# Will this change to a Trainium2 kernel pass its check?

The kernel runs 3 model parts in a row (beit, dsv2, gptneo) on the 8 cores of one Trainium2 chip. It is written with Tile and Bass and kept as a source tree under src/, which a build step joins into one file. The check builds it, runs it in the instruction-level simulator with the race detector on, and compares the outputs with a reference. The source before the change passes.

## The change

~~~diff
--- a/src/beit/stages.py
+++ b/src/beit/stages.py
@@ -67,7 +67,8 @@
         dsv2.fold_query(k)
         done = {}
         with tc.tile_critical(name="beit_out", done=done):
-            k.load(done, "beit.wup", "dsv2.wg1", stream.behind(nc, s, done, t.mixT))
+            stream.behind(nc, t.mixr[:])
+            k.load(done, "beit.wup", "beit.wdn")
             warm(nc, arena, c, 6, 10)
             at = out_proj.project(nc, arena, c, t, s)
             warm(nc, arena, c, 6, 12)
@@ -85,7 +86,8 @@
         done = {}
         with tc.tile_critical(name="beit_mlp", done=done):
             nc.scalar.preload_act_table_set("gelu_apprx_tanh_and_others")
-            k.load(done, "dsv2.sg1", "dsv2.sg1", stream.behind(nc, s, done, t.hs3))
+            stream.behind(nc, t.hall0[:])
+            k.load(done, "dsv2.sg1", "dsv2.sg1")
             warm(nc, arena, c, 6, 1)
             at = mlp.up(nc, arena, c, t, s)
             done[(s.pe, at[0])] = [t.wup[:], *[x[:] for x in mlp.landing(t)]]
--- a/src/common/exchange.py
+++ b/src/common/exchange.py
@@ -9,13 +9,14 @@
 def scatter(cc, n, dst, src, pattern="R p S c -> S p R c"):
     inc = cc.remote_dma_broadcast_einops(dst, src, remote_sem=cc.sems[n], rearrange=pattern)
     cc.wait_inc(cc.sems[n], inc, acquire=[dst])
-def to_root(tc, cc, n, dst, src):
+def to_root(tc, cc, *sends):
     for arm in tc.SwitchCoreId([mybir.EngineType.Pool], n=128):
         rank = arm.logical % CORES
-        if rank:
-            peer = get_cc_xor_peer_info(arm.logical, rank)
-            cc.remote_dma(dst[:, rank, :], src, remote_sem=cc.sems[n], pid=peer.peer_pid, routing_id=peer.peer_routing_id,
-                          dma_engine_mask=peer.peer_dma_mask)
-        else:
-            cc.wait_inc(cc.sems[n], AT_ROOT, acquire=[dst])
+        for n, dst, src in sends:
+            if rank:
+                peer = get_cc_xor_peer_info(arm.logical, rank)
+                cc.remote_dma(dst[:, rank, :], src, remote_sem=cc.sems[n], pid=peer.peer_pid, routing_id=peer.peer_routing_id,
+                              dma_engine_mask=peer.peer_dma_mask)
+            else:
+                cc.wait_inc(cc.sems[n], AT_ROOT, acquire=[dst])
 
--- a/src/common/order.py
+++ b/src/common/order.py
@@ -1,12 +1,12 @@
 ORDER = (
     "beit.x0", "beit.x1", "beit.x2", "beit.x3", "beit.wq", "beit.wk", "beit.wv", "beit.hank0", "beit.hank1",
     "beit.wo", "beit.bor", "beit.lsr", "dsv2.cos", "dsv2.sin", "dsv2.grow", "dsv2.lift", "dsv2.wqr", "dsv2.wg0",
-    "beit.wup", "beit.wdn", "dsv2.wg1",
+    "beit.wup", "beit.wdn",
     "dsv2.sg1",
     "gptneo.k0", "gptneo.k1", "dsv2.wo", "dsv2.su1",
-    "dsv2.wg2", "dsv2.wu0",
-    "dsv2.wu1", "dsv2.wu2", "dsv2.wd0", "dsv2.wd1", "dsv2.wd3", "dsv2.ws0", "dsv2.ws1", "dsv2.ws2",
-    "gptneo.wq", "gptneo.wk", "gptneo.wv", "gptneo.v0", "gptneo.v1", "gptneo.wo0", "gptneo.wo1",
+    "dsv2.wu0", "dsv2.wg1", "dsv2.wu1", "dsv2.wg2", "dsv2.wu2", "dsv2.wd0", "dsv2.wd1", "dsv2.wd3", "dsv2.ws0", "dsv2.ws1", "dsv2.ws2",
+    "gptneo.wq", "gptneo.wk", "gptneo.wv",
+    "gptneo.v0", "gptneo.v1", "gptneo.wo0", "gptneo.wo1",
 )
 BESIDE, SHORT = ("gptneo.wo0", "gptneo.wo1"), 1024
 NUMBER = {name: n for n, name in enumerate(ORDER)}
--- a/src/common/stream.py
+++ b/src/common/stream.py
@@ -14,11 +14,8 @@
 def landed(engine, s, *names):
     for name in names:
         engine.wait_ge(s.ring[NUMBER[name] % RING], 16 * (NUMBER[name] // RING + 1))
-def behind(nc, s, done, x, at=0):
-    nc.sync.clobber_nop([nc.sync.lower_ap(x[:])])
-    nc.sync.nop().then_inc(s.sp, 1)
-    done[(s.sp, at + 1)] = [x[:]]
-    return at + 1
+def behind(nc, x):
+    nc.sync.keepalive_nop([nc.sync.lower_ap(x)])
 def own(nc, s, done, pairs, tensor, at):
     for dst, src in pairs:
         nc.sync.dma_start(dst, src).then_inc(s.own, 16)
--- a/src/dsv2/stages.py
+++ b/src/dsv2/stages.py
@@ -53,7 +53,6 @@
     with tc.collective(replica_groups=EVERY, shared_outs=[x[:] for x in (*hidden.landed(t), t.ssall)], sems=4) as cc:
         done = {}
         with tc.tile_critical(name="dsv2_out", done=done):
-            k.load(done, "dsv2.wg2", "dsv2.wu0", stream.behind(nc, s, done, t.mixs1))
             warm(nc, arena, c, 5, 2)
             at = out_proj.run(nc, arena, c, t, s)
             done.update({(s.dve, 2): [t.xgs0[:]], (s.dve, 3): [t.xgs1[:]], (s.dve, 6): [t.xgs2[:]], (s.dve, 7): [t.x2T[:]], (s.act, 4): [t.x2T[:]]})
@@ -69,11 +68,12 @@
     nc.gpsimd.memset(k.g.oall[:], 0.0)
     done, h = {}, Counts(s)
     with tc.tile_critical(name="dsv2_up", done=done):
-        sp = k.load(done, "dsv2.wu1", "dsv2.wd3", stream.behind(nc, s, done, t.xgs2))
+        stream.behind(nc, t.x0[:])
+        sp = k.load(done, "dsv2.wu0", "dsv2.wd3")
         warm(nc, arena, c, 7, 3)
         of = hidden.Experts(nc, arena, c, t, s, h, k.slots).run()
         nc.sync.wait_ge(*of["selected", 15])
-        k.load(done, "dsv2.ws0", "gptneo.wo1", sp)
+        k.load(done, "dsv2.ws0", "gptneo.wv", sp)
         finish(done, of["product", TILES[5], 1], t.wg, t.wu, t.xs)
         finish(done, of["spread",], t.comb, t.hid6, *[arena.banks[i] for i in (6, 7)])
         finish(done, of["selected", 15], t.xr)
@@ -100,6 +100,8 @@
 def rows(k, a):
     s, t, h, done = k.s, k.d, Counts(k.s), {}
     with k.tc.tile_critical(name=f"dsv2_rows{a}", done=done):
+        if a == 0:
+            k.load(done, "gptneo.v0", "gptneo.wo1")
         tile = out_sums.Rows(k.nc, k.arena, t, k, h, a)
         tile.fill()
         for q in range(4):
@@ -111,18 +113,20 @@
     scatter(cc, 1 + n, landed(t)[n][:], src[:] if n > 1 else src[:].rearrange("p (s c) -> p s c", s=8))
 def landed(t):
     return t.yall0, t.yall1, t.yall2, t.yall3
-def sent(k, cc, n):
+def part(k, n):
     t = k.d
     own, out = (t.y1n0, t.y1n1, t.y1n2, t.y1n3)[n], (t.y1all0, t.y1all1, t.y1all2, t.y1all3)[n]
-    to_root(k.tc, cc, 5 + n, out[:], own[:])
-    rows = k.outs[1][min(n, 2) * 128:(min(n, 2) + 1) * 128, :]
-    rows = rows.rearrange("p (r c) -> p r c", r=8)[:, :, (0, 0, 0, 128)[n]:(256, 256, 128, 256)[n]]
-    k.out((rows[:, 0, :], own[:]), (rows[:, 1:8, :], out[:, 1:8, :]))
-def last_sum(k, cc):
+    rows = k.outs[1][min(n, 2) * 128:(min(n, 2) + 1) * 128, :].rearrange("p (r c) -> p r c", r=8)
+    return (5 + n, out[:], own[:]), rows[:, :, (0, 0, 0, 128)[n]:(256, 256, 128, 256)[n]]
+def sent(k, cc, parts, *more):
+    every = [part(k, n) for n in parts]
+    to_root(k.tc, cc, *more, *(send for send, _ in every))
+    k.out(*((rows[:, 0, :], own) for (_, _, own), rows in every), *((rows[:, 1:8, :], out[:, 1:8, :]) for (_, out, _), rows in every))
+def last_sums(k):
     nc, arena, c, s, t, h, done = k.nc, k.arena, k.c, k.s, k.d, Counts(k.s), {}
-    with k.tc.tile_critical(name="dsv2_sum3", done=done):
-        total.add_up_on_pe(nc, arena, c, t, h, 3, 2)
+    with k.tc.tile_critical(name="dsv2_sums", done=done):
+        for n, (part, own) in enumerate(((t.yall1, t.y1n1), (t.yall2, t.y1n2), (t.yall3, t.y1n3))):
+            finish(done, total.add_up_on_pe(nc, arena, c, t, h, 1 + n, n), part, own, arena.banks[n])
         seeded = gptneo.seed(k)
-        settle(done, s, h.last(), [t.yall3, t.x2n, t.y1n3, *seeded, c.eye, arena.banks[2]])
-    sent(k, cc, 3)
+        settle(done, s, h.last(), [t.x2n, *seeded, c.eye])
 
--- a/src/gptneo/stages.py
+++ b/src/gptneo/stages.py
@@ -1,9 +1,8 @@
 from src.beit.finish import row_tiles
 from src.common.counts import Counts, finish
-from src.common.exchange import to_root
 from src.common.sems import settle
 from src.dsv2.down import Rows
-from src.dsv2.finish import add_up, add_up_on_pe
+from src.dsv2.finish import add_up
 from src.gptneo import attention as mix
 from src.gptneo import norm, out_proj, qkv, weights
 def keys(k):
@@ -55,20 +54,18 @@
         settle(done, s, h.last(), [d.y16all, d.comb, d.comb1, d.ysc, d.ys1, d.hid6, d.wd, t.xT, t.cen, t.hg, t.sq, t.wq, t.wk, t.wv,
                                    c.eye, c.ones, c.cols_a, c.cols_b, c.eps5])
 def attend(k):
-    nc, arena, c, s, t, d, h, done = k.nc, k.arena, k.c, k.s, k.g, k.d, Counts(k.s), {}
+    nc, arena, c, s, t, h, done = k.nc, k.arena, k.c, k.s, k.g, Counts(k.s), {}
     with k.tc.tile_critical(name="gptneo_mix", done=done):
         of_sc = mix.scores(nc, arena, c, t, h)
         of_p, of_diag = mix.softmax(nc, arena, c, t, h, of_sc)
-        finish(done, add_up_on_pe(nc, arena, c, d, h, 1, 0), d.yall1, d.y1n1, arena.banks[0])
-        finish(done, add_up_on_pe(nc, arena, c, d, h, 2, 1), d.yall2, d.y1n2, arena.banks[1])
         of_mix = mix.mix(nc, arena, c, t, h, s, of_p, of_diag)
         of_os = out_proj.share(nc, arena, t, h, s, of_mix)
         finish(done, of_os, t.os)
-        settle(done, s, h.last(), [t.qb, t.prod, t.kp, t.sT, t.small, t.pe, t.p, t.diag, t.pT, t.vp, t.vn, t.mix, t.wo, d.x2n,
+        settle(done, s, h.last(), [t.qb, t.prod, t.kp, t.sT, t.small, t.pe, t.p, t.diag, t.pT, t.vp, t.vn, t.mix, t.wo,
                                    c.eye, c.eye32, c.ones32, *[arena.banks[i] for i in (4, 5, 6, 7)]])
-def sent(k, cc):
+def shares(k):
     t = k.g
-    to_root(k.tc, cc, 9, t.oall[:], t.os[:].rearrange("p t j -> p (t j)"))
+    return 9, t.oall[:], t.os[:].rearrange("p t j -> p (t j)")
 def seed(k):
     out_proj.seed(k.nc, k.arena, k.c, k.g)
     return [k.g.xb, k.c.eye32, k.arena.banks[6], k.arena.banks[7]]
--- a/src/schedule.py
+++ b/src/schedule.py
@@ -41,13 +41,11 @@
         dsv2.spread(k, cc, 1)
         gptneo.begin(k)
         dsv2.spread(k, cc, 2)
-        dsv2.sent(k, cc, 0)
+        dsv2.spread(k, cc, 3)
         beit.output(k)
         gptneo.attend(k)
-        dsv2.spread(k, cc, 3)
-        dsv2.sent(k, cc, 1)
-        gptneo.sent(k, cc)
-        dsv2.sent(k, cc, 2)
-        dsv2.last_sum(k, cc)
+        dsv2.sent(k, cc, (0,), gptneo.shares(k))
+        dsv2.last_sums(k)
+        dsv2.sent(k, cc, (1, 2, 3))
         gptneo.output(k)
 
~~~

## Review

The diff drops the s.sp count from stream.behind and replaces its clobber_nop by a keepalive_nop, reorders ORDER, and lets k.load skip a start count. The diff shows how landed uses the ring, but not how k.load does. This look at src/common/stream.py, named in the diff, asks what load waits for on the ring before it issues a DMA and which semaphore each name then gets.

~~~text
$ cat -n src/common/stream.py | sed -n '1,60p'
1	from src.common.order import BESIDE, NUMBER, ORDER, SHORT
2	from src.common.sems import RING
3	def issue(nc, s, loads, done, first, last, at=0):
4	    numbers = range(NUMBER[first], NUMBER[last] + 1)
5	    for i, n in enumerate(numbers):
6	        dst, src, tensor = loads[ORDER[n]]
7	        cap = {"max_dma_last_dim": SHORT} if ORDER[n] in BESIDE else {}
8	        if n >= RING:
9	            nc.sync.wait_ge(s.ring[n % RING], 16 * (n // RING))
10	        nc.sync.dma_start(dst, src, **cap).then_inc(s.ring[n % RING], 16)
11	        nc.sync.nop().then_inc(s.sp, 1)
12	        done[(s.sp, at + i + 1)] = [tensor[:]]
13	    return at + len(numbers)
14	def landed(engine, s, *names):
15	    for name in names:
16	        engine.wait_ge(s.ring[NUMBER[name] % RING], 16 * (NUMBER[name] // RING + 1))
17	def behind(nc, s, done, x, at=0):
18	    nc.sync.clobber_nop([nc.sync.lower_ap(x[:])])
19	    nc.sync.nop().then_inc(s.sp, 1)
20	    done[(s.sp, at + 1)] = [x[:]]
21	    return at + 1
22	def own(nc, s, done, pairs, tensor, at):
23	    for dst, src in pairs:
24	        nc.sync.dma_start(dst, src).then_inc(s.own, 16)
25	    nc.sync.nop().then_inc(s.sp, 1)
26	    done[(s.sp, at + 1)] = [tensor[:]]
27	    return at + 1
~~~

It answered: line 9 waits for the earlier load on the same ring slot, line 11 bumps s.sp, and landed derives its slot from NUMBER. Renumbering thus matters wherever a ring number or an s.sp count is fixed. This grep, following load, landed, behind and RING from those lines, asks which places load each range, wait on each name, or fix RING and s.sp.

~~~text
$ grep -rnE 'k\.load\(|landed\(|behind\(|RING|s\.sp\b|\.issue\(|issue\(|def load' src
src/gptneo/attention.py:3:from src.common.sems import RING
src/gptneo/attention.py:29:        nc.tensor.wait_ge(s.ring[load % RING], 16 * (load // RING + 1))
src/gptneo/weights.py:4:    landed(nc.tensor, s, f"gptneo.k{head}")
src/gptneo/out_proj.py:10:    landed(nc.tensor, s, "gptneo.wo0", "gptneo.wo1")
src/gptneo/loads.py:3:def loads(t, ins):
src/gptneo/qkv.py:4:from src.common.sems import RING
src/gptneo/qkv.py:10:    nc.tensor.wait_ge(s.ring[load % RING], 16 * (load // RING + 1))
src/schedule.py:23:    def load(self, done, first, last, at=0):
src/schedule.py:24:        return stream.issue(self.nc, self.s, self.loads, done, first, last, at)
src/common/stream.py:2:from src.common.sems import RING
src/common/stream.py:3:def issue(nc, s, loads, done, first, last, at=0):
src/common/stream.py:8:        if n >= RING:
src/common/stream.py:9:            nc.sync.wait_ge(s.ring[n % RING], 16 * (n // RING))
src/common/stream.py:10:        nc.sync.dma_start(dst, src, **cap).then_inc(s.ring[n % RING], 16)
src/common/stream.py:11:        nc.sync.nop().then_inc(s.sp, 1)
src/common/stream.py:12:        done[(s.sp, at + i + 1)] = [tensor[:]]
src/common/stream.py:14:def landed(engine, s, *names):
src/common/stream.py:16:        engine.wait_ge(s.ring[NUMBER[name] % RING], 16 * (NUMBER[name] // RING + 1))
src/common/stream.py:17:def behind(nc, s, done, x, at=0):
src/common/stream.py:19:    nc.sync.nop().then_inc(s.sp, 1)
src/common/stream.py:20:    done[(s.sp, at + 1)] = [x[:]]
src/common/stream.py:25:    nc.sync.nop().then_inc(s.sp, 1)
src/common/stream.py:26:    done[(s.sp, at + 1)] = [tensor[:]]
src/common/consts.py:48:def load_columns(nc, c, s, ins):
src/common/consts.py:54:def load_first(nc, c, s, ins):
src/common/sems.py:1:RING = 24
src/common/sems.py:9:        self.ring = [tc.alloc_semaphore(f"ring{i}") for i in range(RING)]
src/beit/stages.py:18:        k.load(done, "beit.x0", "beit.hank1")
src/beit/stages.py:21:        nc.sync.nop().then_inc(s.sp, 1)
src/beit/stages.py:23:        done.update({(s.sp, 10): [c.rows_a[:], c.rows_b[:]], (s.act, 1): [c.first[:]]})
src/beit/stages.py:50:        sp = k.load(done, "beit.wo", "beit.wo")
src/beit/stages.py:52:        k.load(done, "beit.bor", "dsv2.wg0", sp)
src/beit/stages.py:70:            k.load(done, "beit.wup", "dsv2.wg1", stream.behind(nc, s, done, t.mixT))
src/beit/stages.py:88:            k.load(done, "dsv2.sg1", "dsv2.sg1", stream.behind(nc, s, done, t.hs3))
src/beit/norm_in.py:5:from src.common.sems import RING
src/beit/norm_in.py:14:    nc.vector.wait_ge(s.ring[load % RING], 16 * (load // RING + 1))
src/beit/norm_in.py:24:        nc.scalar.wait_ge(s.ring[load % RING], 16 * (load // RING + 1))
src/beit/mlp.py:5:from src.common.sems import RING
src/beit/mlp.py:13:    nc.tensor.wait_ge(s.ring[load % RING], 16 * (load // RING + 1))
src/beit/mlp.py:33:    nc.tensor.wait_ge(s.ring[load % RING], 16 * (load // RING + 1))
(73 lines in all)
~~~

It answered in part: RING is 24 in src/common/sems.py, and line 24 of src/schedule.py passes at with a default of 0, but the list stopped before src/dsv2. Following k.load, landed and the edited wg1, wg2, wu0 names, this grep asks where src/dsv2 loads, waits on and consumes its weight names.

~~~text
$ grep -rnE 'k\.load\(|landed\(|ring\[|NUMBER|sync\.|keepalive|"dsv2\.w|\.wg[0-9]?\b|\.wu[0-9]?\b|add_up_on_pe|mixs1|xgs2' src/dsv2
src/dsv2/stages.py:18:            nc.sync.wait_ge(s.pe, 5)
src/dsv2/stages.py:19:            k.load(done, "gptneo.k0", "dsv2.su1")
src/dsv2/stages.py:53:    with tc.collective(replica_groups=EVERY, shared_outs=[x[:] for x in (*hidden.landed(t), t.ssall)], sems=4) as cc:
src/dsv2/stages.py:56:            k.load(done, "dsv2.wg2", "dsv2.wu0", stream.behind(nc, s, done, t.mixs1))
src/dsv2/stages.py:59:            done.update({(s.dve, 2): [t.xgs0[:]], (s.dve, 3): [t.xgs1[:]], (s.dve, 6): [t.xgs2[:]], (s.dve, 7): [t.x2T[:]], (s.act, 4): [t.x2T[:]]})
src/dsv2/stages.py:62:        for n, (dst, src) in enumerate(zip(hidden.landed(t), out_proj.sent(t))):
src/dsv2/stages.py:72:        sp = k.load(done, "dsv2.wu1", "dsv2.wd3", stream.behind(nc, s, done, t.xgs2))
src/dsv2/stages.py:75:        nc.sync.wait_ge(*of["selected", 15])
src/dsv2/stages.py:76:        k.load(done, "dsv2.ws0", "gptneo.wo1", sp)
src/dsv2/stages.py:77:        finish(done, of["product", TILES[5], 1], t.wg, t.wu, t.xs)
src/dsv2/stages.py:82:        settle(done, s, h.last(), [*hidden.landed(t), t.ssall, t.rstc, t.sel, t.sils, t.hids, t.sil,
src/dsv2/stages.py:87:    land = [*landed(t), t.y16all, t.y1all0, t.y1all1, t.y1all2, t.y1all3, g.oall]
src/dsv2/stages.py:111:    scatter(cc, 1 + n, landed(t)[n][:], src[:] if n > 1 else src[:].rearrange("p (s c) -> p s c", s=8))
src/dsv2/stages.py:112:def landed(t):
src/dsv2/stages.py:124:        total.add_up_on_pe(nc, arena, c, t, h, 3, 2)
src/dsv2/down.py:50:    landed(nc.tensor, s, "dsv2.wd0", "dsv2.wd1")
src/dsv2/down.py:54:    landed(nc.tensor, s, "dsv2.wd3", "dsv2.ws0", "dsv2.ws1", "dsv2.ws2")
src/dsv2/experts.py:10:def landed(t):
src/dsv2/experts.py:15:    return t.x2[:, :, m, :] if a == 2 else landed(t)[m][:, :, 0, a * 128:a * 128 + 128]
src/dsv2/experts.py:31:            for n, w in enumerate((t.wg, t.wu)):
src/dsv2/experts.py:93:        return self.nc.tensor.matmul(out.shape_from_register(self.three), (t.wg, t.wu)[n][:, k, j * 128:j * 128 + 128],
src/dsv2/routing.py:10:    landed(nc.tensor, s, "dsv2.grow")
src/dsv2/plan.py:3:    "dsv2.wqr": ("raw", 0, [128, 16, 384], BF16),
src/dsv2/plan.py:4:    "dsv2.wkv": ("raw", 12288, [128, 8, 576], BF16),
src/dsv2/plan.py:5:    "dsv2.wkvo": ("raw", 21504, [128, 2, 576], BF16),
src/dsv2/plan.py:6:    "dsv2.wkvs": ("raw", 23808, [128, 576], BF16),
src/dsv2/plan.py:7:    "dsv2.wqc": ("attn", 0, [128, 8, 512], BF16),
src/dsv2/plan.py:9:    "dsv2.wo": ("attn", 21504, [128, 16, 256], BF16),
src/dsv2/plan.py:10:    "dsv2.wg": ("gate", 0, [128, 16, 880], BF16),
src/dsv2/plan.py:11:    "dsv2.wu": ("up", 0, [128, 16, 880], BF16),
src/dsv2/plan.py:12:    "dsv2.wd": ("down", 0, [128, 7, 2048], BF16),
src/dsv2/plan.py:58:    "dsv2.mixs1": ("act", 5888, [128, 384], BF16),
src/dsv2/plan.py:64:    "dsv2.xgs2": ("early", 36352, [128, 2, 128], BF16),
src/dsv2/lift.py:1:from src.common.order import NUMBER
src/dsv2/lift.py:7:    load = NUMBER["dsv2.lift"]
src/dsv2/lift.py:8:    nc.tensor.wait_ge(s.ring[load % RING], 16 * (load // RING + 1))
src/dsv2/finish.py:20:def add_up_on_pe(nc, arena, c, t, h, n, bank):
src/dsv2/attention.py:28:    return t.mixs0, t.mixs1
src/dsv2/weights.py:4:from src.common.order import NUMBER
src/dsv2/weights.py:12:    load = NUMBER["dsv2.wqr"]
(56 lines in all)
~~~

This look at src/schedule.py, also named in the diff, asks which stage comes before and after each moved load, send and sum.

~~~text
$ cat -n src/schedule.py | sed -n '1,55p'
1	from src.beit import stages as beit
2	from src.common import consts, stream
3	from src.common.arena import Arena, Names
4	from src.common.sems import Sems
5	from src.dsv2 import stages as dsv2
6	from src.dsv2 import loads as dsv2_loads
7	from src.dsv2 import plan as dsv2_plan
8	from src.beit import loads as beit_loads
9	from src.beit import plan as beit_plan
10	from src.gptneo import loads as gptneo_loads
11	from src.gptneo import plan as gptneo_plan
12	from src.gptneo import stages as gptneo
13	class Kernel:
14	    def __init__(self, tc, ins, outs):
15	        self.tc, self.nc, self.ins, self.outs = tc, tc.nc, ins, outs
16	        self.arena = Arena(tc.nc)
17	        self.c = Names(self.arena, consts.TABLE)
18	        self.s = Sems(tc)
19	        self.b = Names(self.arena, beit_plan.TABLE)
20	        self.d = Names(self.arena, dsv2_plan.TABLE)
21	        self.g = Names(self.arena, gptneo_plan.TABLE)
22	        self.loads = beit_loads.loads(self.b, ins) | dsv2_loads.loads(self.d, ins) | gptneo_loads.loads(self.g, ins)
23	    def load(self, done, first, last, at=0):
24	        return stream.issue(self.nc, self.s, self.loads, done, first, last, at)
25	    def out(self, *pairs):
26	        with self.tc.If(self.on_sp == 0):
27	            for dst, src in pairs:
28	                self.nc.sync.dma_start(dst, src)
29	def run(tc, ins, outs):
30	    k = Kernel(tc, ins, outs)
31	    beit.start(k)
32	    beit.attention(k)
33	    beit.feed_forward(k)
34	    dsv2.attention(k)
35	    dsv2.experts(k)
36	    with dsv2.sums(k) as cc:
37	        dsv2.last_tokens(k, cc)
38	        dsv2.rows(k, 0)
39	        dsv2.spread(k, cc, 0)
40	        dsv2.rows(k, 1)
41	        dsv2.spread(k, cc, 1)
42	        gptneo.begin(k)
43	        dsv2.spread(k, cc, 2)
44	        dsv2.sent(k, cc, 0)
45	        beit.output(k)
46	        gptneo.attend(k)
47	        dsv2.spread(k, cc, 3)
48	        dsv2.sent(k, cc, 1)
49	        gptneo.sent(k, cc)
50	        dsv2.sent(k, cc, 2)
51	        dsv2.last_sum(k, cc)
52	        gptneo.output(k)
~~~

Both answers came: dsv2.wo is placed in attn, dsv2.wg in gate and dsv2.wu in up (src/dsv2/plan.py 9 to 11), and the last sum is traced after every send but that of part 3, which last_sum makes itself. Open hazards: an SP wait lost by the swap of clobber_nop for keepalive_nop, wg1, wg2 and wu0 arriving after a consumer, banks 0 to 2, send order. This grep asks what both nops order in lib.

~~~text
$ grep -rnE 'keepalive_nop|clobber_nop|def tile_critical' lib/concourse
(library or docs, not printed)
~~~

The grep gave no semantics; it pointed to lib/concourse/tile_rust.pyi 849 for tile_critical and to bass_primitives_rust.pyi 177 and 180 for the nops. Following the done dictionaries in the diff, to which behind no longer adds mixT, hs3, mixs1 or xgs2, this read asks what tile_critical makes of an access and of the done entries.

~~~text
$ cat -n lib/concourse/tile_rust.pyi | sed -n '845,905p'
(library or docs, not printed)
~~~

Those lines only give the signature: done maps a semaphore and count to access patterns, and do not show what an access without an entry gets. This grep in docs, following tile_critical, done and the nops, asks how waits of a critical section are placed and whether a read with no done entry is covered.

~~~text
$ grep -rnE 'keepalive|clobber|done=|`done`|tile_critical|critical section' docs
(library or docs, not printed)
~~~

The grep pointed to docs/trainium-docs/programming-models/02-tile.md, lines 118 to 180; it showed that Tile puts no waits of its own between the instructions of one body, that the values in done start at the section's entry, and that, for uses not visible in operands, a keepalive names a read and a clobber a write. Still open is what a left-out tensor gets, so this read asks what lines 135 to 181 say.

~~~text
$ cat -n docs/trainium-docs/programming-models/02-tile.md | sed -n '135,182p'
(library or docs, not printed)
~~~

They answered: with done=, Tile holds a body instruction for earlier work that touches its tensors, raises the body's wait_ge on a listed semaphore by the count reached on entry, and holds a use of a hand-placed tensor missing from done until all earlier work is over. Between the instructions of one body Tile puts no waits, so wg1, wg2 and wu0 need explicit waits. src/dsv2/experts.py lines 31 and 93 use t.wg and t.wu; this read asks which waits precede the matmul and whether ring numbers follow names.

~~~text
$ cat -n src/dsv2/experts.py | sed -n '86,165p'
86	            self.wait(nc.scalar, ("selected", k))
87	            self.mark("act", nc.scalar.copy(dst, src), "xs", k)
88	        else:
89	            self.wait(nc.vector, ("selected", k))
90	            self.mark("dve", nc.vector.tensor_copy(dst, src), "xs", k)
91	    def product(self, j, n, k):
92	        t, out = self.t, self.arena.bank(BANKS[j][n], 384).rearrange("p (a n) -> p a n", a=3)
93	        return self.nc.tensor.matmul(out.shape_from_register(self.three), (t.wg, t.wu)[n][:, k, j * 128:j * 128 + 128],
94	                                     t.xs[:, k, :, :].shape_from_register(self.three), start=k == 0, stop=k == 15)
95	    def products(self, j, n):
96	        nc, i = self.nc, TILES.index(j)
97	        if n == 0:
98	            self.wait(nc.tensor, *((("hs", x) for x in TILES[:i] if BANKS[x] == BANKS[j]) if i > 2 else [("xs", 14), ("xs", 15)]))
99	        for k in range(16):
100	            mm = self.product(j, n, k)
101	        self.mark("pe", mm, "product", j, n)
102	    def hidden(self, j):
103	        nc, t, i = self.nc, self.t, TILES.index(j)
104	        n, (gate, up) = 64 if j == 5 else 128, (self.arena.bank(bank, 384) for bank in BANKS[j])
105	        sil = t.sil[0:n, i % 2, :]
106	        self.wait(nc.scalar, ("product", j, 0), ("hs", TILES[i - 2] if i > 1 else None))
107	        self.mark("act", nc.scalar.activation(sil, gate[0:n, :], ACT.Silu), "sil", j)
108	        self.wait(nc.vector, ("product", j, 1), ("sil", j))
109	        split = [x.rearrange("p (a h c) -> p a h c", a=3, h=2) for x in (up[0:n, :], sil)]
110	        self.mark("dve", nc.vector.tensor_tensor(tile(t, j)[0:n].rearrange("p h a c -> p a h c"), *split, ALU.mult), "hs", j)
111	    def run(self):
112	        nc, s = self.nc, self.s
113	        arrived(nc.tensor, s, "dsv2.sg1", "dsv2.su1")
114	        for a, m in ((0, 0), (1, 0), (0, 1), (1, 1)):
115	            self.shared(a, m)
116	        for a in range(2):
117	            self.turn_rows(a, 0, 4 + a)
118	        self.roots()
119	        nc.scalar.preload_act_table_set("silu_and_others")
120	        for a in range(2):
121	            self.turn_rows(a, 1, 6 + a)
122	        for a, m, bank, on_act in ((0, 0, 4, False), (1, 0, 5, False), (0, 1, 6, False)):
123	            self.rows(a, m, bank, on_act)
124	        for a in range(2):
125	            self.product_shared(a)
126	        self.rows(1, 1, 7, True)
127	        self.shared(2, 0)
128	        for m in range(2):
129	            self.turn_rows(2, m, 4 + m, ("xr", m, 0))
130	            self.rows(2, m, 4 + m, m == 1)
131	        self.shared(2, 1)
132	        self.product_shared(2)
133	        for k in range(4):
134	            self.selected(k)
135	        for k in range(16):
136	            self.wait(nc.tensor, ("xs", k))
137	            arrived(nc.tensor, s, *("dsv2." + name for name in NEEDS.get(k, ())))
138	            if k == 0:
139	                self.wait(nc.tensor, *(("hids", a) for a in range(3)), ("root",))
140	            for j in TILES[0:2]:
141	                for n in range(2):
142	                    mm = self.product(j, n, k)
143	            if k < 12:
144	                self.selected(k + 4)
145	        last = self.h.mark("pe", mm)
146	        for j in TILES[0:2]:
147	            self.of["product", j, 0] = self.of["product", j, 1] = last
148	        self.turn_shared()
149	        for j in TILES:
150	            if j not in TILES[0:2]:
151	                for n in range(2):
152	                    self.products(j, n)
153	            self.hidden(j)
154	        return self.of
~~~

It answered: line 137 of src/dsv2/experts.py waits for each NEEDS name before the matmul, line 113 uses names too, and line 136 waits on a mark, so renumbering alone moves none of these waits. Next hazard: yall1 and yall2 now stay live across gptneo.attend, and y1n1 and y1n2 are written later. This grep over src asks where those tiles, the attend tiles and the memory regions lie.

~~~text
$ grep -rnE '"dsv2\.(yall|y1n|x2n|x0|wkvs)[0-9]?": ?\(|"gptneo\.(qb|prod|kp|sT|small|pe|p|diag|pT|vp|vn|mix|wo|os|xb|v|oall)": ?\(|"beit\.(mixr|hall0)": ?\(|"(raw|attn|gate|up|down|act|early|late|ring|tail|y|out|sum|sums|mid|keep)": ?[0-9(\[]|^    [A-Za-z_"]+ ?[:=] ?\(?[0-9]{3,},?|^NEEDS|^    (finish|settle)\(.*(mixr|hall0|x0)' src
src/gptneo/plan.py:3:    "gptneo.kp": ("raw", 0, [128, 2, 16, 128], BF16),
src/gptneo/plan.py:4:    "gptneo.vp": ("raw", 8192, [128, 2, 16, 128], BF16),
src/gptneo/plan.py:8:    "gptneo.wo": ("attn", 16384, [128, 2, 2048], BF16),
src/gptneo/plan.py:9:    "gptneo.oall": ("early", 36352, [128, 8, 256], BF16),
src/gptneo/plan.py:16:    "gptneo.qb": ("up", 23936, [128, 32], BF16),
src/gptneo/plan.py:17:    "gptneo.vn": ("up", 24000, [128, 32], F32),
src/gptneo/plan.py:18:    "gptneo.prod": ("up", 24128, [128, 32], F32),
src/gptneo/plan.py:19:    "gptneo.sT": ("up", 24256, [128, 32], F32),
src/gptneo/plan.py:20:    "gptneo.pT": ("up", 24384, [128, 32], BF16),
src/gptneo/plan.py:21:    "gptneo.mix": ("up", 24448, [128, 32], BF16),
src/gptneo/plan.py:22:    "gptneo.small": ("up", 24512, [32, 16], F32),
src/gptneo/plan.py:23:    "gptneo.diag": ("up", 24576, [32, 32], F32),
src/gptneo/plan.py:24:    "gptneo.p": ("up", 24704, [32, 128], BF16),
src/gptneo/plan.py:25:    "gptneo.os": ("up", 24960, [128, 16, 16], BF16),
src/gptneo/plan.py:26:    "gptneo.xb": ("up", 25472, [128, 16, 16], F32),
src/gptneo/plan.py:28:    "gptneo.pe": ("up", 27008, [32, 129], F32),
src/common/arena.py:7:    "gate": (10752, 28160),
src/common/arena.py:8:    "up": (38912, 28160),
src/common/arena.py:9:    "down": (67072, 28672),
src/common/arena.py:10:    "attn": (95744, 29696),
src/common/arena.py:11:    "raw": (125440, 30720),
src/common/arena.py:12:    "early": (156160, 42496),
src/common/arena.py:13:    "act": (198656, 13984),
src/beit/plan.py:29:    "beit.hall0": ("up", 10240, [128, 8, 2, 64], BF16),
src/beit/plan.py:37:    "beit.mixr": ("up", 26624, [128, 8, 64], BF16),
src/dsv2/experts.py:9:NEEDS = {0: ("wg0", "wu0"), 6: ("wg1", "wu1"), 11: ("wg2", "wu2")}
src/dsv2/plan.py:6:    "dsv2.wkvs": ("raw", 23808, [128, 576], BF16),
src/dsv2/plan.py:67:    "dsv2.x2n": ("act", 5376, [128, 3, 256], F32),
src/dsv2/plan.py:68:    "dsv2.x0": ("raw", 8192, [128, 8, 1, 256], BF16),
src/dsv2/plan.py:86:    "dsv2.yall0": ("gate", 0, [128, 8, 256], BF16),
src/dsv2/plan.py:87:    "dsv2.yall1": ("gate", 4096, [128, 8, 256], BF16),
src/dsv2/plan.py:88:    "dsv2.yall2": ("gate", 8192, [128, 8, 128], BF16),
src/dsv2/plan.py:89:    "dsv2.yall3": ("gate", 10240, [128, 8, 128], BF16),
src/dsv2/plan.py:97:    "dsv2.y1n0": ("gate", 25088, [128, 256], BF16),
src/dsv2/plan.py:98:    "dsv2.y1n1": ("gate", 25600, [128, 256], BF16),
src/dsv2/plan.py:99:    "dsv2.y1n2": ("gate", 26112, [128, 128], BF16),
src/dsv2/plan.py:100:    "dsv2.y1n3": ("gate", 26368, [128, 128], BF16),
~~~

It answered: yall1 to yall3 fill gate 4096 to 12288 and y1n1 to y1n3 gate 25600 to 26624, while the printed attend tiles lie in raw, attn and up, so no bytes are shared. Still open are banks 0 to 2 and waits of the three add_up_on_pe calls, now one body. This read asks what src/dsv2/finish.py line 20 onwards waits for and touches.

~~~text
$ cat -n src/dsv2/finish.py | sed -n '1,45p'
1	from concourse import mybir
2	from src.common.pe import accumulate, empty, turn
3	ALU = mybir.AluOpType
4	def residual_rows(nc, arena, c, t, s):
5	    blocks = [t.x2T[:, m, a * 128:(a + 1) * 128] for a in range(3) for m in range(2)]
6	    turn(nc, arena.bank(5), blocks[0:4], c.eye32).then_inc(s.pe, 1)
7	    turn(nc, arena.bank(6), blocks[4:6], c.eye32).then_inc(s.pe, 1)
8	    nc.vector.wait_ge(s.pe, 1)
9	    empty(nc, s, False, t.x2n[:, 0:2, :], arena.bank(5).rearrange("p (a c) -> p a c", a=2))
10	    nc.scalar.wait_ge(s.pe, 2)
11	    empty(nc, s, True, t.x2n[:, 2, :], arena.bank(6, 256))
12	    return 2, 1, 1, 0
13	def add_up(nc, t, h, part, a):
14	    four, own = t.four, (t.y1n0, t.y1n1, t.y1n2)[a]
15	    for out, x, y in ((four[:], part[:, 0:4, :], part[:, 4:8, :]), (four[:, 0:2, :], four[:, 0:2, :], four[:, 2:4, :]),
16	                      (four[:, 2, :], four[:, 0, :], t.x2n[:, a, :]), (own[:], four[:, 1, :], four[:, 2, :])):
17	        mark = h.mark("dve", nc.vector.tensor_tensor(out, x, y, ALU.add))
18	        nc.vector.wait_ge(*mark)
19	    return mark
20	def add_up_on_pe(nc, arena, c, t, h, n, bank):
21	    part, own, rows = {1: (t.yall1, t.y1n1, t.x2n[:, 1, :]), 2: (t.yall2, t.y1n2, t.x2n[:, 2, 0:128]), 3: (t.yall3, t.y1n3, t.x2n[:, 2, 128:256])}[n]
22	    y = arena.bank(bank, part.shape[2])
23	    nc.vector.wait_ge(*h.mark("pe", accumulate(nc, y, ((c.eye[:], part[:, r, :]) for r in range(8)))))
24	    return h.mark("dve", nc.vector.tensor_tensor(own[:], y, rows, ALU.add))
~~~

It answered: each add_up_on_pe call has its own bank, with DVE waiting on the PE mark (lines 22 to 24). Open: whether settle overwrites the key finish just set in dsv2_sums, whether mixr, hall0 and x0 are listed in done, and what spread 3 sends. This grep over src asks for the lines that fill done, list those tiles, and define spread's source.

~~~text
$ grep -rnE 'mixr|hall0|setdefault|def (settle|finish|spread|sums|landing)\(|done\[\(?sem|extend\(|^    src = |^    (src|own), |AT_ROOT =|return t\.x0|return \(?t\.hall|t\.ys?[0-9]\b|y_?own|yn3|ysend' src
src/common/counts.py:12:def finish(done, mark, *tensors):
src/common/counts.py:13:    done.setdefault(mark, []).extend(x[:] for x in tensors)
src/common/exchange.py:4:AT_ROOT = 3 * 16 + 4 * 8
src/common/sems.py:10:def settle(done, s, at, tensors):
src/common/sems.py:13:            done.setdefault((sem, value), []).extend(x[:] for x in tensors)
src/beit/stages.py:62:    land = [t.mixr, *mlp.landing(t), t.yall0, t.yall1, t.yall2, t.yall3, *dsv2.landing(k), k.d.rall, k.d.wkv]
src/beit/stages.py:64:        scatter(cc, 0, t.mixr[:], t.mixT[:], "R p (S c) -> S p R c")
src/beit/stages.py:77:            settle(done, s, at, [t.mixr, t.wo, t.lsa, t.bor, t.x1, t.stats, t.aggr, t.small, t.hn, t.x1bT, t.bls, c.eye, c.eye32, c.halves, c.ones,
src/beit/stages.py:94:                done.setdefault((s.act, at[1] - 6 + 2 * p), []).append(y[:])
src/beit/mlp.py:8:def landing(t):
src/beit/mlp.py:9:    return t.hall0, t.hall1, t.hall2, t.hall3
src/beit/plan.py:29:    "beit.hall0": ("up", 10240, [128, 8, 2, 64], BF16),
src/beit/plan.py:37:    "beit.mixr": ("up", 26624, [128, 8, 64], BF16),
src/beit/out_proj.py:12:def spread(nc, arena, c, bank, row, stop=True):
src/beit/out_proj.py:39:            mm = nc.tensor.matmul(arena.banks[4][64 * n:64 * n + 64, :], t.mixr[:, k, :], t.wo[:, k, n * 512:(n + 1) * 512],
src/dsv2/stages.py:85:def sums(k):
src/dsv2/stages.py:98:        settle(done, s, h.last(), [*[hidden.tile(t, j) for j in TILES], t.wd, t.ysc, t.ys1, t.comb, t.comb1, t.hid6, *arena.banks[5:8]])
src/dsv2/stages.py:107:        settle(done, s, h.last(), [t.comb, t.comb1, t.ysc, t.ys1, t.hid6, t.wd, tile.sent()])
src/dsv2/stages.py:108:def spread(k, cc, n):
src/dsv2/stages.py:110:    src = (t.ysrc0, t.ysrc1, t.ysrc2, t.ysrc3)[n]
src/dsv2/stages.py:116:    own, out = (t.y1n0, t.y1n1, t.y1n2, t.y1n3)[n], (t.y1all0, t.y1all1, t.y1all2, t.y1all3)[n]
src/dsv2/down.py:45:                for dst, src in halves(arena, t.ys1, last, banks, i):
src/dsv2/down.py:63:        each(t.ys1[:, 2, :], t.comb1[0:64, tokens])
src/dsv2/down.py:85:                        nc.tensor.matmul(self.banks[p][:, :], t.comb1[0:64, tokens], self.features(t.ys1[:, self.a, :], p), start=False, stop=False)
src/dsv2/experts.py:11:    return t.x0, t.x1, t.x2
src/dsv2/start.py:35:def landing(k):
~~~

It answered: finish and settle extend a done key and do not overwrite it, mixr is settled at src/beit/stages.py 77, hall0 is one of the mlp.landing tiles and x0 one of the hidden.landed tiles. Spread 3 sends ysrc3, whose writer was not printed.

## Verdict

1. The change delays wg1, wg2 and wu0 to dsv2_up and v0 to wo1 to dsv2_rows0, renumbers the ring, replaces the clobber in behind by a keepalive, and regroups sums and sends.
2. Ring: stream.py 9 makes SP wait for the earlier load on a slot; landed derives slot and value from NUMBER. RING is 24, so wu0, at 25, waits on slot 1. No wait changes meaning.
3. Weights: experts.py 9 and 137 wait by name before k 0, 6 and 11; the new order wu0, wg1, wu1, wg2, wu2 issues them ahead of the SP wait for selected 15, so no cycle appears.
4. Keepalive: mixr and x0 are settled, and hall0 is in the landing list of done. v0 to wo1 now load later than before; x0, at raw 8192 under vp, is settled in dsv2_up, an earlier section.
5. Sums: yall1 to yall3 (gate 4096 to 12288) and y1n1 to y1n3 (gate 25600 to 26624) miss the printed attend tiles; banks 0, 1 and 2 differ, and finish.py 23 and 24 order PE and DVE. finish and settle extend keys.
6. Sends: each keeps its own semaphore and AT_ROOT; in to_root only the root's arm has a wait_inc.
7. Weightiest, still open: the writer of ysrc3. The attend body in the diff shows no producer of it, so it is likely ready after gptneo.begin.

Forecast: passes.

## The check

~~~text
tile_stack_beit_dsv2_gptneo.py: 48 modules, 2102 lines
Relative error of output 0 in the simulator: 3.510e-03
Relative error of output 1 in the simulator: 5.961e-03
Relative error of output 2 in the simulator: 6.539e-03
1 passed
~~~

## What the pass rests on

The run answered: the kernel passes, with errors from 3.510e-03 to 6.539e-03. The change put wu0, wg1 and wg2 into the SP stream of dsv2_up, ahead of the SP wait for selected 15, and experts.py line 137 needs them before it goes on. This read asks what exact order the changed src/dsv2/stages.py gives the loads and that wait.

~~~text
$ cat -n src/dsv2/stages.py | sed -n '50,110p'
50	        columns(k)
51	def experts(k):
52	    nc, tc, arena, c, s, t = k.nc, k.tc, k.arena, k.c, k.s, k.d
53	    with tc.collective(replica_groups=EVERY, shared_outs=[x[:] for x in (*hidden.landed(t), t.ssall)], sems=4) as cc:
54	        done = {}
55	        with tc.tile_critical(name="dsv2_out", done=done):
56	            warm(nc, arena, c, 5, 2)
57	            at = out_proj.run(nc, arena, c, t, s)
58	            done.update({(s.dve, 2): [t.xgs0[:]], (s.dve, 3): [t.xgs1[:]], (s.dve, 6): [t.xgs2[:]], (s.dve, 7): [t.x2T[:]], (s.act, 4): [t.x2T[:]]})
59	            settle(done, s, at, [t.wo, t.mix0, t.mix1, t.resid, t.residg, t.sq, t.ssrow, c.cols_b, c.ones, c.eye,
60	                                 *[arena.banks[i] for i in range(6)]])
61	        for n, (dst, src) in enumerate(zip(hidden.landed(t), out_proj.sent(t))):
62	            gather(cc, n, beit.flat(dst), src[:].rearrange("p k c -> p (k c)"))
63	        gather(cc, 3, t.ssall[:], t.ssrow[:], "R p c -> S (R p) c")
64	    done = {}
65	    with tc.tile_critical(name="dsv2_x2rows", done=done):
66	        at = total.residual_rows(nc, arena, c, t, s)
67	        settle(done, s, at, [t.x2T, t.x2n, c.eye32, arena.banks[5], arena.banks[6]])
68	    nc.gpsimd.memset(k.g.oall[:], 0.0)
69	    done, h = {}, Counts(s)
70	    with tc.tile_critical(name="dsv2_up", done=done):
71	        stream.behind(nc, t.x0[:])
72	        sp = k.load(done, "dsv2.wu0", "dsv2.wd3")
73	        warm(nc, arena, c, 7, 3)
74	        of = hidden.Experts(nc, arena, c, t, s, h, k.slots).run()
75	        nc.sync.wait_ge(*of["selected", 15])
76	        k.load(done, "dsv2.ws0", "gptneo.wv", sp)
77	        finish(done, of["product", TILES[5], 1], t.wg, t.wu, t.xs)
78	        finish(done, of["spread",], t.comb, t.hid6, *[arena.banks[i] for i in (6, 7)])
79	        finish(done, of["selected", 15], t.xr)
80	        for j in TILES:
81	            finish(done, of["hs", j], hidden.tile(t, j), *[arena.banks[i] for i in hidden.BANKS[j]])
82	        settle(done, s, h.last(), [*hidden.landed(t), t.ssall, t.rstc, t.sel, t.sils, t.hids, t.sil,
83	                                   c.ones, c.eye, c.ones32, c.eps6])
84	@contextmanager
85	def sums(k):
86	    t, g = k.d, k.g
87	    land = [*landed(t), t.y16all, t.y1all0, t.y1all1, t.y1all2, t.y1all3, g.oall]
88	    with k.tc.collective(replica_groups=EVERY, shared_outs=[x[:] for x in land], sems=10) as cc:
89	        yield cc
90	def last_tokens(k, cc):
91	    nc, arena, s, t, h, done = k.nc, k.arena, k.s, k.d, Counts(k.s), {}
92	    with k.tc.tile_critical(name="dsv2_last", done=done):
93	        of_y16, of_pair = out_sums.last_tokens(nc, arena, t, h, k)
94	        finish(done, of_y16, t.y16s, t.x2T, arena.banks[4])
95	        for bank, marks in zip(arena.banks[0:4], of_pair):
96	            for mark in marks:
97	                finish(done, mark, bank)
98	        settle(done, s, h.last(), [*[hidden.tile(t, j) for j in TILES], t.wd, t.ysc, t.ys1, t.comb, t.comb1, t.hid6, *arena.banks[5:8]])
99	    gather(cc, 0, t.y16all[:], t.y16s[:].rearrange("p k t -> p (k t)"))
100	def rows(k, a):
101	    s, t, h, done = k.s, k.d, Counts(k.s), {}
102	    with k.tc.tile_critical(name=f"dsv2_rows{a}", done=done):
103	        if a == 0:
104	            k.load(done, "gptneo.v0", "gptneo.wo1")
105	        tile = out_sums.Rows(k.nc, k.arena, t, k, h, a)
106	        tile.fill()
107	        for q in range(4):
108	            finish(done, tile.free[q], tile.banks[q])
109	        settle(done, s, h.last(), [t.comb, t.comb1, t.ysc, t.ys1, t.hid6, t.wd, tile.sent()])
110	def spread(k, cc, n):
~~~

Lines 135 to 144 of src/dsv2/experts.py call selected and wait by name in the same loop, but the engine that marks selected was not read. This read asks which engine waits inside selected, and what import stands behind arrived.

~~~text
$ cat -n src/dsv2/experts.py | sed -n '1,80p'
1	from concourse import mybir
2	from src.common.norms import inv_root
3	from src.common.stream import landed as arrived
4	from src.dsv2.config import TILES
5	ALU = mybir.AluOpType
6	ACT = mybir.ActivationFunctionType
7	BANKS = {5: (0, 1), 4: (2, 3), 3: (4, 5), 0: (0, 1), 1: (2, 3), 2: (4, 5)}
8	SPREAD = 7
9	NEEDS = {0: ("wg0", "wu0"), 6: ("wg1", "wu1"), 11: ("wg2", "wu2")}
10	def landed(t):
11	    return t.x0, t.x1, t.x2
12	def tile(t, j):
13	    return (t.hs0, t.hs1, t.hs2, t.hs3, t.hs4, t.hs5)[j]
14	def piece(t, a, m):
15	    return t.x2[:, :, m, :] if a == 2 else landed(t)[m][:, :, 0, a * 128:a * 128 + 128]
16	class Experts:
17	    def __init__(self, nc, arena, c, t, s, h, shapes):
18	        self.nc, self.arena, self.c, self.t, self.s, self.h = nc, arena, c, t, s, h
19	        self.one, self.three = shapes[0:2]
20	        self.of = {}
21	    def mark(self, engine, inst, *key):
22	        self.of[key] = self.h.mark(engine, inst)
23	    def wait(self, engine, *keys):
24	        for key in keys:
25	            if key in self.of:
26	                engine.wait_ge(*self.of[key])
27	    def shared(self, a, m):
28	        nc, t = self.nc, self.t
29	        x = piece(t, a, m)
30	        for r in range(8):
31	            for n, w in enumerate((t.wg, t.wu)):
32	                mm = nc.tensor.matmul(self.arena.banks[a][:, n * 176:n * 176 + 176], x[:, r, :], w[:, 2 * r + m, 704:880],
33	                                      start=r == m == n == 0, stop=r == 7 and m == n == 1)
34	        if m:
35	            self.mark("pe", mm, "shared", a)
36	    def roots(self):
37	        nc, t, out = self.nc, self.t, self.arena.bank(3, 3)
38	        for a in range(3):
39	            mm = nc.tensor.matmul(out[:, a:a + 1], t.ssall[:, a * 128:a * 128 + 128], self.c.ones32[0:8, 0:1], start=True, stop=True)
40	        self.mark("pe", mm, "ss")
41	        self.wait(nc.scalar, ("ss",))
42	        inv_root(nc, self.s, self.h.at["act"], t.rstc[:], out, self.c.eps6[:], 1.0 / 2048)
43	        self.h.at["act"] += 2
44	        self.of["root",] = self.s.act, self.h.at["act"]
45	    def turn_rows(self, a, m, bank, *free):
46	        nc, tp, x = self.nc, self.arena.bank16(bank), piece(self.t, a, m)
47	        self.wait(nc.tensor, *free)
48	        for r in range(8):
49	            last = nc.tensor.transpose(tp[:, r * 128:r * 128 + 128], x[:, r, :], self.c.eye[:])
50	        self.mark("pe", last, "turned", a, m)
51	    def rows(self, a, m, bank, on_act):
52	        nc, t, root = self.nc, self.t, self.t.rstc[:, a:a + 1]
53	        dst, src = t.xr[:, a, :, m, :], self.arena.bank16(bank).rearrange("p (r f) -> p r f", r=8)
54	        engine = nc.scalar if on_act else nc.vector
55	        self.wait(engine, ("turned", a, m), ("root",))
56	        if on_act:
57	            self.mark("act", nc.scalar.activation(dst, src, ACT.Copy, scale=root), "xr", a, m)
58	        else:
59	            self.mark("dve", nc.vector.tensor_scalar(dst, src, root, None, ALU.mult), "xr", a, m)
60	    def product_shared(self, a):
61	        nc, t, bank, root = self.nc, self.t, self.arena.banks[a], self.t.rstc[:, a:a + 1]
62	        self.wait(nc.scalar, ("shared", a), ("root",))
63	        self.mark("act", nc.scalar.activation(t.sils[:, a, :], bank[:, 0:176], ACT.Silu, scale=root), "sils", a)
64	        self.wait(nc.vector, ("sils", a))
65	        self.mark("dve", nc.vector.scalar_tensor_tensor(t.hids[:, a, :], bank[:, 176:352], root, t.sils[:, a, :], ALU.mult, ALU.mult), "hids", a)
66	    def turn_shared(self):
67	        nc, t, tp = self.nc, self.t, self.arena.bank16(SPREAD)
68	        self.wait(nc.tensor, *(("hids", a) for a in range(3)), ("xs", 15))
69	        for a in range(3):
70	            nc.tensor.transpose(tp[64:128, 512 + a * 128:640 + a * 128], t.hids[:, a, 0:64], self.c.eye[:])
71	        for a in range(3):
72	            last = nc.tensor.transpose(tp[0:112, a * 128:a * 128 + 128], t.hids[:, a, 64:176], self.c.eye[:])
73	        self.mark("pe", last, "turned shared")
74	        self.wait(nc.vector, ("turned shared",))
75	        self.mark("dve", nc.vector.tensor_copy(t.comb[64:128, :], tp[64:128, 512:896]), "five")
76	        self.mark("dve", nc.vector.tensor_copy(t.hid6[0:112, :], tp[0:112, 0:384]), "spread")
77	    def selected(self, k):
78	        nc, t, bank = self.nc, self.t, self.arena.banks[4 + k % 4]
79	        self.wait(nc.tensor, *((("xr", a, m) for a in range(3) for m in range(2)) if k == 0 else [("xs", k - 4)]))
80	        for a in range(3):
~~~

The lines answered: src/dsv2/stages.py 72 issues wu0 to wd3 ahead of the SP wait for selected 15 at line 75, and experts.py 79 makes the tensor engine wait inside selected, with line 3 binding arrived to the landed function of stream.py. Is it this SP order that keeps the section from a cycle? The patch only moves that load behind the wait.

The change puts wu0, wg1 and wg2 into the SP stream of dsv2_up, so the order of SP in src/dsv2/stages.py guards the section: line 72 issues wu0 to wd3 before line 75 waits for selected 15. With the load behind that wait, SP waits for selected 15, which is traced at k 11 of experts.py line 135. At k 0 line 137 makes the tensor engine wait for wu0, which SP has then not issued. Neither can go on, and the kernel should stop in a deadlock of the run.

~~~diff
--- a/src/dsv2/stages.py
+++ b/src/dsv2/stages.py
@@ -69,10 +69,10 @@
     done, h = {}, Counts(s)
     with tc.tile_critical(name="dsv2_up", done=done):
         stream.behind(nc, t.x0[:])
-        sp = k.load(done, "dsv2.wu0", "dsv2.wd3")
         warm(nc, arena, c, 7, 3)
         of = hidden.Experts(nc, arena, c, t, s, h, k.slots).run()
         nc.sync.wait_ge(*of["selected", 15])
+        sp = k.load(done, "dsv2.wu0", "dsv2.wd3")
         k.load(done, "dsv2.ws0", "gptneo.wv", sp)
         finish(done, of["product", TILES[5], 1], t.wg, t.wu, t.xs)
         finish(done, of["spread",], t.comb, t.hid6, *[arena.banks[i] for i in (6, 7)])
~~~

Likely a deadlock of the run in the simulator: the tensor engine should wait on ring slot 1 for wu0 (number 25, value 32), while SP waits for the count of selected 15. No race should be reported first.

~~~text
tile_stack_beit_dsv2_gptneo.py: 48 modules, 2102 lines
E   concourse.bass_interp.DeadlockException: Deadlock detected!
Core 4 deadlocked waiting for Sem101 (pe), sem=122 is_ge 134 in I-2482
Core 4 deadlocked waiting for Sem101 (pe), sem=122 is_ge 144 in I-6593
Core 4 deadlocked waiting for Sem101 (pe), sem=122 is_ge 124 in I-2166
Core 4 deadlocked waiting for Sem113 (ring1), sem=16 is_ge 32 in I-2144
Core 4 deadlocked waiting for Sem101 (pe), sem=122 is_ge 123 in I-2155
(cores stuck: [0, 1, 2, 3, 4, 5, 6, 7]; every core's waits and its program are in check.log)
1 failed
~~~

## Why

In src/dsv2/stages.py, the dsv2_up section issues wu0 to wd3 on SP before SP waits for selected 15. In src/dsv2/experts.py, lines 9 and 137 make the tensor engine wait by name for wg0 and wu0 at k 0, and selected 15 is traced later, at k 11. The changed kernel passed; with that load moved behind the wait, all eight cores were stuck. Core 4's printed waits show ring1 at 16 against 32, the slot and value of wu0 (number 25), and pe at 122 in the others. The runs do not isolate the keepalive, the later v0 to wo1 load, or the regrouped sums and sends. In the versions that passed, SP issued wu0, wu1 and wu2 ahead of its wait for selected 15; with wu0 to wd3 behind it, the kernel deadlocked.

Read before the verdict: src/common/stream.py:1-60, src/schedule.py:1-55, lib/concourse/tile_rust.pyi:845-905, docs/trainium-docs/programming-models/02-tile.md:135-182, src/dsv2/experts.py:86-165, src/dsv2/finish.py:1-45.
